# Will this change to a Trainium2 kernel pass its check?

The kernel runs 3 model parts in a row (gptneo, yuan, nllbd) on the 8 cores of one Trainium2 chip. It is written with Tile and Bass and kept as a source tree under src/, which a build step joins into one file. The check builds it, runs it in the instruction-level simulator with the race detector on, and compares the outputs with a reference. The source before the change passes.

## The change

~~~diff
--- a/src/common/arena.py
+++ b/src/common/arena.py
@@ -22,7 +22,9 @@
         ("p0", [128, 128], F32), ("p1", [128, 128], F32), ("pn", [128, 256], BF16), ("pt", [128, 256], BF16),
         ("pd", [128, 8, 256], BF16),
     )),
-    (E, 8192, (("y1_all", [128, 16, 70], F32),)),
+    (E, 8192, (
+        ("all_x1", [128, 8, 70], F32), ("parts_z", [128, 8, 128], BF16), ("all_z", [128, 8, 128], BF16),
+    )),
     (E + 8192, 16384, (("spread", [128, 8, 1024], BF16),)),
     (D, 24576, (("pick", [8, 8, 128], BF16), ("causal", [128, 128], BF16))),
     (E + 8192, 16384, (
@@ -40,20 +42,21 @@
         ("p3", [128, 2, 384], BF16), ("inv3", [128, 2, 128], BF16), ("pt3", [128, 2, 384], BF16),
         ("shift3", [128, 2], F32), ("tot3", [128, 2], F32), ("mixt3", [128, 128], BF16), ("mixtc", [128, 128], BF16),
         ("own_x2", [128, 128], F32), ("msg_x2", [128, 70], F32), ("msg_x3", [128, 70], F32),
-        ("own_x3", [128, 128], F32), ("x_own3", [128, 64], F32), ("hidt3", [128, 512], BF16),
-        ("part3", [128, 8, 128], BF16), ("y2", [128, 128], BF16),
+        ("own_x3", [128, 128], F32), ("hidt3", [128, 512], BF16),
+        ("part3", [128, 8, 128], BF16), ("y2", [128, 128], BF16), ("z", [128, 128], BF16),
     )),
     (E + 24576, END - E - 24576, (
         ("ident", [128, 128], BF16), ("perm", [128, 128], BF16), ("unperm", [128, 128], BF16), ("ones", [1, 128], BF16),
         ("mhalf", [128, 1], F32), ("spare", [128, 1], F32), ("own8", [128, 8], F32),
         ("gb", [128, 32], F32), ("b_down", [1, 256], BF16), ("g_next", [1, 256], BF16), ("g_next32", [128, 2], F32),
         ("stats", [128, 4, 6], F32), ("mv", [128, 2], F32), ("rstd", [128, 1], F32), ("y0", [128, 256], BF16),
-        ("msg0", [128, 129], F32), ("msgs0", [128, 8, 129], F32), ("y0_all", [128, 8, 256], BF16),
-        ("w_o", [128, 16, 256], BF16), ("turns", [1, 192], BF16), ("cos", [128, 128], F32), ("sin", [128, 64], F32),
+        ("msg0", [128, 129], F32), ("msgs0", [128, 8, 129], F32), ("y0_all", [128, 2, 1024], BF16),
+        ("w_o", [128, 2, 2048], BF16), ("turns", [1, 192], BF16), ("cos", [128, 128], F32), ("sin", [128, 64], F32),
         ("ms", [128, 1], F32), ("rs", [128, 1], F32), ("rsq", [128, 1], F32), ("q16", [128, 256], BF16),
         ("v16", [128, 256], BF16), ("s_new", [128, 2], F32), ("p_new", [128, 2], F32), ("shift", [128, 2], F32),
         ("sum", [128, 2], F32), ("tot", [128, 2], F32), ("diag0", [128, 128], BF16), ("diag1", [128, 128], BF16),
-        ("mixt", [128, 256], BF16), ("mixes", [128, 8, 256], BF16), ("y1", [128, 2, 70], F32),
+        ("mixt", [128, 256], BF16), ("part_x", [128, 8, 128], BF16), ("part_z", [128, 8, 128], BF16),
+        ("parts_x", [128, 8, 128], BF16), ("msg_x1", [128, 70], F32),
         ("gb3f", [128, 6, 8], F32), ("own3t", [128, 6], F32), ("up3t", [128, 4], F32), ("kct", [128, 384], BF16),
         ("vc", [128, 384], BF16), ("own3", [6, 128], BF16), ("cols3", [3, 128], BF16), ("up3", [4, 128], BF16),
     )),
--- a/src/common/banks.py
+++ b/src/common/banks.py
@@ -12,11 +12,13 @@
     "qt": (2,),
     "scores": (0, 1),
     "mix": (2,),
-    "y1": (3,),
+    "out": (6, 7, 0, 1),
+    "x": (3,),
     "turn3": (6, 7),
     "proj": (0, 1, 2),
     "scores_own": (3, 0),
     "weights": (6, 7),
+    "z": (4,),
     "mix3": (1,),
     "mem": (6, 7),
     "merge": (4,),
--- a/src/common/exchange.py
+++ b/src/common/exchange.py
@@ -2,6 +2,8 @@
 SENT = 16
 def gather(k, out, src, sem):
     k.pool.remote_dma_broadcast_einops(out, src, k.sem[sem], k.sem["sent"], repeat="R p c -> S p R c")
+def gather_halves(k, out, src, sem):
+    k.pool.remote_dma_broadcast_einops(out, src, k.sem[sem], k.sem["sent"], repeat="R p h c -> S p h R c")
 def gather_rows(k, out, src, sem):
     pattern = "R (j t) c -> S (R j) t c"
     k.pool.remote_dma_broadcast_einops(out, src, k.sem[sem], k.sem["sent"], repeat=pattern, sizes={"t": 8})
--- a/src/common/pe.py
+++ b/src/common/pe.py
@@ -7,7 +7,7 @@
         mm = k.pe.transpose(bank[:, n * 128 : n * 128 + 128], tile, k.at["ident"][:, :])
     return mm
 def warm(k, count):
-    rhs = k.at["w_o"][:, 0:2, :].rearrange("p t n -> p (t n)")
+    rhs = k.at["w_o"][:, 0, 0:512]
     for _ in range(count):
         k.pe.matmul(k.psum["awake"][0][:, :], k.at["ident"][:, :], rhs)
 
--- /dev/null
+++ b/src/common/reduce.py
@@ -0,0 +1,6 @@
+from src.common import exchange, pe
+def total(k, out, extra, unit, parts, arrived):
+    pe.chain(k, out, extra, stop=False)
+    k.pe.wait_ge(k.sem[arrived], exchange.ALL)
+    return pe.chain(k, out, [(unit, parts[:, r, :]) for r in range(8)], start=False)
+
--- a/src/gptneo/config.py
+++ b/src/gptneo/config.py
@@ -1,6 +1,5 @@
 WIDTH, HIDDEN, TOKENS = 2048, 8192, 128
 OWN = HIDDEN // 8
-COLS = WIDTH // 8
 EPS = 1e-05
 X_LOADS = 0
 UP_LOADS = 1
@@ -10,6 +9,5 @@
     "gptneo_w_up": (None, ("core_a", "core_b", "hbm")),
     "gptneo_b_up": (("core_a", "core_b", "hbm"),),
     "gptneo_w_down": (("core_a", "core_b", "hbm"), None),
-    "gptneo_b_down": (("core_a", "core_b", "hbm"),),
 }
 
--- a/src/gptneo/down.py
+++ b/src/gptneo/down.py
@@ -16,9 +16,9 @@
                 mm.then_inc(sem["down_pe"], 1)
     for n in range(4):
         engine, done = ((k.act, sem["down_act"]), (k.dve, sem["down_dve"]))[n % 2]
-        out = at["part"][:, 2 * n : 2 * n + 2, :].rearrange("p a c -> p (a c)")
+        out = at["part"][:, n % 2 * 4 : n % 2 * 4 + 4, n // 2 * 128 : n // 2 * 128 + 128]
         engine.wait_ge(sem["down_pe"], n + 1)
-        evac.copy(k, engine, out, k.psum["down1"][n][:, :]).then_inc(done, 1)
+        evac.copy(k, engine, out, k.psum["down1"][n][:, :].rearrange("p (s c) -> p s c", s=4)).then_inc(done, 1)
     k.pool.wait_ge(sem["down_act"], 2)
     k.pool.wait_ge(sem["down_dve"], 2)
     exchange.scatter(k, at["parts"][:, :, :], at["part"][:, :, :], "got_parts")
--- a/src/gptneo/finish.py
+++ b/src/gptneo/finish.py
@@ -1,14 +1,12 @@
-from src.common import exchange
+from src.common import exchange, reduce
 from src.common.names import ACT, BF16, OP
+from src.gptneo.load import OWN
 def emit(k):
     at, sem = k.at, k.sem
     acc = k.psum["y0"][0][:, 0:256]
-    k.pe.wait_ge(sem["x_own"], 16)
-    k.pe.matmul(acc, at["perm"][:, :], at["x_own"][:, :], start=True, stop=False)
-    k.pe.matmul(acc, at["ones"][:, :], at["b_down"][:, :], start=False, stop=False)
-    k.pe.wait_ge(sem["got_parts"], exchange.ALL)
-    for r in range(8):
-        mm = k.pe.matmul(acc, at["perm"][:, :], at["parts"][:, r, :], start=False, stop=r == 7)
+    k.pe.wait_ge(sem["own"], 16 * OWN)
+    extra = [(at["perm"][:, :], at["x_own"][:, :]), (at["ones"][:, :], at["b_down"][:, :])]
+    mm = reduce.total(k, acc, extra, at["perm"][:, :], at["parts"], "got_parts")
     mm.then_inc(sem["sum_pe"], 1)
     k.dve.wait_ge(sem["sum_pe"], 1)
     k.dve.tensor_copy(at["y0"][:, :], acc).then_inc(sem["sum_dve"], 1)
--- a/src/gptneo/load.py
+++ b/src/gptneo/load.py
@@ -1,6 +1,5 @@
 from concourse import bass
-from src.gptneo import config
-SMALL = 3
+SMALL = 1
 def up(k):
     w = k.ins["gptneo_w_up"][:, :].rearrange("(t p) n -> p t n", p=128)
     out = [(k.at["x"][:, :], k.ins["gptneo_x"][:, :], None)]
@@ -15,13 +14,13 @@
         (k.at["gb_rows"][16:32, :], b.rearrange("(t p) -> t p", p=128)),
     ]
 def small(k):
-    return [
-        (k.at["b_up"][:, :], k.ins["gptneo_b_up"][:].unsqueeze(0)),
-        (k.at["b_down"][:, :], k.ins["gptneo_b_down"][:].unsqueeze(0)),
-        (k.at["g_next"][:, :], k.ins["yuan_g_a"][:].unsqueeze(0)),
-    ]
+    return [(k.at["b_up"][:, :], k.ins["gptneo_b_up"][:].unsqueeze(0))]
+OWN = 6
 def own_columns(k):
     k.core = k.pool.partition_id()
-    cols = bass.ds(k.core * config.COLS, config.COLS)
-    k.pool.dma_start(k.at["x_own"][:, :], k.ins["gptneo_x"][:, cols]).then_inc(k.sem["x_own"], 16)
+    rows = [(n, k.ins[source][:].unsqueeze(0)) for n, source in (("b_down", "gptneo_b_down"), ("g_next", "yuan_g_a"))]
+    for half in range(2):
+        cols, place = bass.ds(k.core * 128 + 1024 * half, 128), slice(128 * half, 128 * half + 128)
+        for n, src in [("x_own", k.ins["gptneo_x"][:, :]), *rows]:
+            k.pool.dma_start(k.at[n][:, place], src[:, cols]).then_inc(k.sem["own"], 16)
 
--- a/src/gptneo/plan.py
+++ b/src/gptneo/plan.py
@@ -1,5 +1,5 @@
 SEMAPHORES = (
-    "rows", "small", "x_own",
+    "rows", "small", "own",
     "n1_dve", "n1_pe", "n1_act",
     "up_pe", "up_act",
     "down_pe", "down_act", "down_dve",
--- a/src/nllbd/finish.py
+++ b/src/nllbd/finish.py
@@ -1,13 +1,11 @@
-from src.common import bias, exchange, pe
+from src.common import bias, exchange, pe, reduce
 from src.common.names import OP
 def emit(k):
     at, sem = k.at, k.sem
     acc = k.psum["y2"][0][:, 0:128]
-    pe.chain(k, acc, [bias.along_columns(k, at["cols3"], 2, slice(0, 128))], stop=False)
+    extra = [bias.along_columns(k, at["cols3"], 2, slice(0, 128))]
     pe.warm(k, 7)
-    k.pe.wait_ge(sem["got_parts3"], exchange.ALL)
-    pairs = [(at["ident"][:, :], at["parts3"][:, r, :]) for r in range(8)]
-    pe.chain(k, acc, pairs, start=False).then_inc(sem["fin_pe"], 1)
+    reduce.total(k, acc, extra, at["ident"][:, :], at["parts3"], "got_parts3").then_inc(sem["fin_pe"], 1)
     k.dve.wait_ge(sem["fin_pe"], 1)
     k.dve.tensor_tensor(at["y2"][:, :], acc, at["own_x3"][:, :], OP.add).then_inc(sem["fin_dve"], 1)
     k.pool.wait_ge(sem["fin_dve"], 1)
--- a/src/nllbd/load.py
+++ b/src/nllbd/load.py
@@ -1,4 +1,3 @@
-from concourse import bass
 from src.nllbd import config
 def small(k):
     vec = lambda n: k.ins[f"nllbd_{n}"][:]
@@ -24,7 +23,4 @@
     up, down = tiles(k, "w_up"), k.ins["nllbd_w_down"][:, :].rearrange("(t p) n -> p t n", p=128)
     loads = out(k, "w_co", ("got_x2", 16)) + [(k.at["w_up3"][:, t : t + 4, :], up[:, t : t + 4, :], None) for t in (0, 4)]
     return loads + [(k.at["w_down3"][:, t : t + 2, :], down[:, t : t + 2, :], None) for t in (0, 2)]
-def own_columns(k):
-    words = k.at["y1_all"][:, :, :].rearrange("p n c -> p (n c)")
-    k.pool.dma_start(k.at["x_own3"][:, :], words[:, bass.ds(k.core * 70, 64)]).then_inc(k.sem["own3"], 16)
 
--- a/src/nllbd/merge.py
+++ b/src/nllbd/merge.py
@@ -6,8 +6,7 @@
     at, sem, acc, i = k.at, k.sem, k.psum["merge"][0][:, 0:128], config.O_LOADS[u]
     pairs = [bias.along_columns(k, at["cols3"], u, slice(0, 128))]
     if u == 0:
-        k.pe.wait_ge(sem["own3"], 16)
-        pairs.append((at["ident"][:, :], at["x_own3"][:, :].bitcast(BF16)))
+        pairs.append((at["ident"][:, :], at["msg_x1"][:, 0:64].bitcast(BF16)))
     pe.chain(k, acc, pairs, stop=False)
     k.pe.wait_ge(sem[f"ring{i % RING}"], LOAD * (i // RING + 1))
     k.pe.wait_ge(sem[arrived], exchange.ALL)
--- a/src/nllbd/plan.py
+++ b/src/nllbd/plan.py
@@ -1,5 +1,5 @@
 SEMAPHORES = (
-    "small3", "own3",
+    "small3",
     "pick", "causal",
     "ln", "ln_pe", "ln_act", "ln_dve",
     "proj_pe", "proj_act", "proj_dve",
@@ -8,13 +8,13 @@
     "merge_pe", "merge",
     "mlp_pe", "mlp_act", "mlp_dve", "fin_pe", "fin_dve",
     "got_mix3", "got_x2", "got_mixc", "got_x3", "got_parts3", "got_y2",
-    "att_done", "att_sent", "y2_here", "mlp_done",
+    "att_done", "att_sent", "z_here", "y2_here", "mlp_done",
 )
 SHARED = "ident", "mhalf", "w_o", "pick", "gb3f", "cols3", "own_x2"
 NORM = "h3", "ht3", "mv3", "rstd3"
 ATTENTION = (
-    "y1_all", "own3t", "causal", "kct", "vc", "w_att", "qkt", "qct", "v3", "p3", "inv3", "pt3", "shift3", "tot3", "mixt3",
-    "mixes3", "x_own3", "msg_x2", "all_x2", "w_o3", "mem", "memt", "w_ck", "w_cv",
+    "all_x1", "msg_x1", "unperm", "part_z", "parts_z", "own3t", "causal", "kct", "vc", "w_att", "qkt", "qct", "v3", "p3", "inv3", "pt3", "shift3", "tot3", "mixt3",
+    "mixes3", "msg_x2", "all_x2", "w_o3", "mem", "memt", "w_ck", "w_cv",
 )
 MLP = (
     "up3t", "mixesc", "own_x3", "msg_x3", "all_x3", "hidt3", "part3", "y2", "parts3",
@@ -26,7 +26,8 @@
     banks = [b[:, :] for b in k.bank]
     return {
         (k.sem["att_done"], 1): whole(k, (*SHARED, *NORM, *ATTENTION)) + banks,
-        (k.sem["att_sent"], 1): whole(k, ("mixtc", "mixesc")),
+        (k.sem["att_sent"], 1): whole(k, ("mixtc", "mixesc", "y0", "z")),
+        (k.sem["z_here"], 1): whole(k, ("all_z",)),
     }
 def mlp_done(k):
     rest = whole(k, (*SHARED, *NORM, *MLP)) + [b[:, :] for b in k.bank]
--- a/src/schedule.py
+++ b/src/schedule.py
@@ -7,7 +7,7 @@
 from src.nllbd import load as nllbd_load
 from src.nllbd import norm as nllbd_norm
 from src.nllbd import vectors as nllbd_vectors
-from src.yuan import keys, output, project, rotate, scores, soft, values, vectors
+from src.yuan import keys, output, partial, project, rotate, scores, soft, values, vectors
 from src.yuan import config as yuan
 from src.yuan import load as yuan_load
 def gptneo_layer(k):
@@ -18,7 +18,7 @@
     stream.feed(k, 0, load.up(k) + load.down(k))
     stream.feed(k, yuan.KEY_LOADS[0], keys_values[:12], ahead=4)
     stream.feed(k, yuan.W_LOADS, w_qk, ahead=4)
-    stream.feed(k, yuan.KEY_LOADS[12], keys_values[12:])
+    stream.feed(k, yuan.KEY_LOADS[12], keys_values[12:] + yuan_load.w_o(k))
     stream.feed(k, nllbd.ATT_LOADS, [load for i in range(3) for load in nllbd_load.projection(k, i)])
     consts.make(k)
     k.act.wait_ge(k.sem["boot"], consts.BOOT)
@@ -44,8 +44,8 @@
     rotate.emit(k)
     bias.make(k)
     consts.causal(k, nllbd.NEG)
-    stream.batch(k, "w_o", yuan_load.w_o(k), k.pool)
-    exchange.gather(k, k.at["y0_all"][:, :, :], k.at["y0"][:, :], "got_y0")
+    halves = k.at["y0_all"][:, :, :].rearrange("p h (r c) -> p h r c", r=8)
+    exchange.gather_halves(k, halves, k.at["y0"][:, :].rearrange("p (h c) -> p h c", h=2), "got_y0")
     first = yuan.EARLY[1]
     for n in range(32):
         if first + n < 32:
@@ -53,13 +53,14 @@
         scores.emit(k, n)
     soft.emit(k)
     values.emit(k)
-    output.emit(k)
+    partial.emit(k)
+    output.hand_over(k)
 def attention(k):
     at, sem = k.at, k.sem
     stream.feed(k, nllbd.ATT_LOADS + 3, nllbd_load.attention(k))
-    nllbd_load.own_columns(k)
     k.pe.wait_ge(sem["causal"], 2)
-    nllbd_norm.emit(k, 0, at["y1_all"], "got_y1")
+    nllbd_norm.emit(k, 0, at["all_x1"], "got_x1")
+    output.scatter_rest(k)
     nllbd_project.own(k)
     k.pe.wait_ge(sem["proj_act"], 2)
     k.pe.wait_ge(sem["proj_dve"], 1)
@@ -68,8 +69,9 @@
         at["mixt3"][:, :], at["mixes3"][:, :, :], "got_mix3",
     )
     memory.turn(k)
-    pe.warm(k, 2)
+    output.rest(k)
     merge.emit(k, 0, at["mixes3"], "got_mix3")
+    output.gather_rest(k)
     memory.keys(k)
     pe.warm(k, 2)
     k.pe.wait_ge(sem["got_x2"], exchange.ALL)
@@ -85,8 +87,11 @@
     )
     pe.warm(k, 8)
     k.dve.nop().then_inc(sem["att_done"], 1)
-    k.pool.wait_ge(sem["sent"], 8 * exchange.SENT)
+    k.pool.wait_ge(sem["sent"], 10 * exchange.SENT)
     k.pool.nop().then_inc(sem["att_sent"], 1)
+    k.act.wait_ge(sem["got_z"], exchange.ALL)
+    k.act.clobber_nop([k.act.lower_ap(at["all_z"][:, :, :])])
+    k.act.nop().then_inc(sem["z_here"], 1)
 def mlp_half(k):
     at, sem = k.at, k.sem
     stream.feed(k, nllbd.O_LOADS[1], nllbd_load.mlp(k))
@@ -100,7 +105,7 @@
     k.sp.wait_ge(sem["got_y2"], exchange.ALL)
     k.sp.clobber_nop([k.sp.lower_ap(at["y2_all"][:, :, :])])
     k.sp.nop().then_inc(sem["y2_here"], 1)
-    k.pool.wait_ge(sem["sent"], 11 * exchange.SENT)
+    k.pool.wait_ge(sem["sent"], 13 * exchange.SENT)
     k.pool.nop().then_inc(sem["mlp_done"], 1)
 def run(k):
     with k.tc.tile_critical(name="gptneo_yuan", no_gpsimd_drain=True):
@@ -108,14 +113,16 @@
         yuan_layer(k)
         pe.warm(k, 10)
         k.pool.wait_ge(k.sem["sent"], 5 * exchange.SENT)
-        for name in ("y0", "y1"):
-            k.sp.wait_ge(k.sem["got_" + name], exchange.ALL)
-            k.sp.clobber_nop([k.sp.lower_ap(k.at[name + "_all"][:, :, :])])
+        for arrived, name in (("got_y0", "y0_all"), ("got_x1", "all_x1")):
+            k.sp.wait_ge(k.sem[arrived], exchange.ALL)
+            k.sp.clobber_nop([k.sp.lower_ap(k.at[name][:, :, :])])
     with k.tc.tile_critical(name="attention", done=plan.attention_done(k)):
         attention(k)
     for f in range(4):
         k.sp.dma_start(k.outs[0][f::4, :], k.flat("y0_all")[32 * f : 32 * f + 32, :])
-    k.sp.dma_start(k.outs[1][:, :].rearrange("p (n c) -> p n c", n=16), k.at["y1_all"][:, :, 0:64].bitcast(BF16))
+    x = k.at["all_x1"][:, :, 0:64].bitcast(BF16)
+    k.sp.dma_start(k.outs[1][:, 0:1024].rearrange("p (r c) -> p r c", r=8), x)
+    k.act.dma_start(k.outs[1][:, 1024:2048], k.flat("all_z"))
     k.tc.no_sync_barrier()
     with k.tc.tile_critical(sync_engine=DVE, name="mlp", done=plan.mlp_done(k)):
         mlp_half(k)
--- a/src/yuan/config.py
+++ b/src/yuan/config.py
@@ -1,20 +1,19 @@
 from src.gptneo.config import END_LOADS
 WIDTH, HEADS, DEPTH, PAST = 2048, 2, 128, 128
-COLS = WIDTH // 8
 EPS, SCALE = 1e-06, 0.088388348
 EARLY = 14, 24
-KEY_LOADS = (*range(END_LOADS, END_LOADS + 12), *range(END_LOADS + 16, END_LOADS + 20))
+KEY_LOADS = (*range(END_LOADS, END_LOADS + 12), *range(END_LOADS + 20, END_LOADS + 24))
 W_LOADS = END_LOADS + 12
-VALUE_LOADS = END_LOADS + 20
-LAST_LOADS = END_LOADS + 36
+VALUE_LOADS = END_LOADS + 24
+O_LOADS = END_LOADS + 40
+LAST_LOADS = END_LOADS + 42
 EIGHT = ("core_a", "core_b", "hbm")
 SHARDS = {
-    "yuan_g_a": (EIGHT,),
     "yuan_w_q": (None, EIGHT),
     "yuan_w_k": (None, EIGHT),
     "yuan_w_v": (None, EIGHT),
     "yuan_k_past": (None, EIGHT, None, None),
     "yuan_v_past": (None, EIGHT, None, None),
-    "yuan_w_o": (None, EIGHT),
+    "yuan_w_o": (EIGHT, None),
 }
 
--- a/src/yuan/load.py
+++ b/src/yuan/load.py
@@ -1,8 +1,9 @@
 def blocks(past):
     return past[:, :, :, :].rearrange("(g f) h (p r) e -> (f h p) g (r e)", f=4, r=8)
 def projection(k, c):
-    src = k.ins["yuan_w_" + "qkv"[c]][:, :].rearrange("(r p i) n -> p r (i n)", p=128, i=2)
-    return [(k.at["w_qkv"][:, c, r : r + 4, :], src[:, r : r + 4, :]) for r in (0, 4)]
+    src = k.ins["yuan_w_" + "qkv"[c]][:, :].rearrange("(a r q i) n -> a q r (i n)", a=2, q=64, i=2)
+    place = k.at["w_qkv"][:, c, :, :]
+    return [(place[64 * a : 64 * a + 64, r : r + 4, :], src[a, :, r : r + 4, :]) for r in (0, 4) for a in (0, 1)]
 def keys(k):
     past, gates = blocks(k.ins["yuan_k_past"]), {0: ("up_pe", 2), 16: ("down_pe", 4)}
     return [(k.at["kv"][:, n : n + 2, :], past[:, n : n + 2, :], gates.get(n)) for n in range(0, 32, 2)]
@@ -13,6 +14,6 @@
     cos, sin = k.ins["yuan_cos"][0:1, :], k.ins["yuan_sin"][0:1, :]
     return [(k.at["turns"][:, 64 * i : 64 * i + 64], src) for i, src in enumerate((cos, cos, sin))]
 def w_o(k):
-    src = k.ins["yuan_w_o"][:, :].rearrange("(t p) n -> p t n", p=128)
-    return [(k.at["w_o"][:, t : t + 4, :], src[:, t : t + 4, :]) for t in (0, 4, 8, 12)]
+    src = k.ins["yuan_w_o"][:, :].rearrange("(h p) n -> p h n", h=2)
+    return [(k.at["w_o"][:, h, :], src[:, h, :], None) for h in range(2)]
 
--- a/src/yuan/output.py
+++ b/src/yuan/output.py
@@ -1,27 +1,28 @@
-from src.common import exchange, pe
-from src.common.names import ACT, BF16
-def emit(k):
-    at, sem = k.at, k.sem
-    k.pool.wait_ge(sem["mix_act"], 1)
-    exchange.gather(k, at["mixes"][:, :, :], at["mixt"][:, :], "got_mix")
-    k.pe.wait_ge(sem["w_o"], 16 * 4)
-    k.pe.wait_ge(sem["qkv_act"], 1)
-    acc = k.psum["y1"][0][:, 0:256]
-    k.pe.matmul(acc, at["unperm"][:, :], at["y0"][:, :], start=True, stop=False)
+from src.common import evac, exchange, pe, reduce
+from src.common.names import BF16
+def hand_over(k):
+    at, sem, acc = k.at, k.sem, k.psum["x"][0][:, 0:128]
     pe.warm(k, 8)
-    k.pe.wait_ge(sem["got_mix"], exchange.ALL)
-    for t in range(16):
-        mm = k.pe.matmul(
-            acc, at["mixes"][:, t // 2, t % 2 * 128 : t % 2 * 128 + 128], at["w_o"][:, t, :], start=False, stop=t == 15
-        )
-    mm.then_inc(sem["o_pe"], 1)
-    k.act.wait_ge(sem["o_pe"], 1)
-    y1 = at["y1"][:, :, 0:64].bitcast(BF16)
-    k.act.activation(y1, acc.rearrange("p (n c) -> p n c", n=2), ACT.Copy).then_inc(sem["o_act"], 1)
-    k.dve.wait_ge(sem["o_act"], 1)
-    for n in range(2):
-        k.dve.bn_stats(at["y1"][:, n, 64:70], y1[:, n, :]).then_inc(sem["o_act"], 1)
-    k.pool.wait_ge(sem["o_act"], 3)
-    flat = [at[name][:, :, :].rearrange("p n c -> p (n c)") for name in ("y1_all", "y1")]
-    exchange.gather(k, flat[0].rearrange("p (r c) -> p r c", r=8), flat[1], "got_y1")
+    extra = [(at["unperm"][:, :], at["y0"][:, 0:128])]
+    reduce.total(k, acc, extra, at["ident"][:, :], at["parts_x"], "got_parts_x").then_inc(sem["x_pe"], 1)
+    x = at["msg_x1"][:, 0:64].bitcast(BF16)
+    k.dve.wait_ge(sem["x_pe"], 1)
+    evac.copy(k, k.dve, x, acc).then_inc(sem["x_dve"], 1)
+    k.dve.wait_ge(sem["x_dve"], 1)
+    k.dve.bn_stats(at["msg_x1"][:, 64:70], x).then_inc(sem["x_dve"], 1)
+    k.pool.wait_ge(sem["x_dve"], 2)
+    exchange.gather(k, at["all_x1"][:, :, :], at["msg_x1"][:, :], "got_x1")
+def scatter_rest(k):
+    k.pool.wait_ge(k.sem["o_act"], 2)
+    k.pool.wait_ge(k.sem["o_dve"], 2)
+    exchange.scatter(k, k.at["parts_z"][:, :, :], k.at["part_z"][:, :, :], "got_parts_z")
+def rest(k):
+    at, sem, acc = k.at, k.sem, k.psum["z"][0][:, 0:128]
+    extra = [(at["unperm"][:, :], at["y0"][:, 128:256])]
+    reduce.total(k, acc, extra, at["ident"][:, :], at["parts_z"], "got_parts_z").then_inc(sem["z_pe"], 1)
+    k.act.wait_ge(sem["z_pe"], 1)
+    evac.copy(k, k.act, at["z"][:, :], acc).then_inc(sem["z_act"], 1)
+def gather_rest(k):
+    k.pool.wait_ge(k.sem["z_act"], 1)
+    exchange.gather(k, k.at["all_z"][:, :, :], k.at["z"][:, :], "got_z")
 
--- /dev/null
+++ b/src/yuan/partial.py
@@ -0,0 +1,22 @@
+from src.common import evac, exchange
+from src.common.names import LOAD, RING
+from src.yuan import config
+def emit(k):
+    at, sem = k.at, k.sem
+    for i in (config.O_LOADS, config.O_LOADS + 1):
+        k.pe.wait_ge(sem[f"ring{i % RING}"], LOAD * (i // RING + 1))
+    k.pe.wait_ge(sem["mix_act"], 1)
+    for n, bank in enumerate(k.psum["out"]):
+        for h in range(2):
+            mix, w = at["mixt"][:, h * 128 : h * 128 + 128], at["w_o"][:, h, n * 512 : n * 512 + 512]
+            mm = k.pe.matmul(bank[:, :], mix, w, start=h == 0, stop=h == 1)
+        mm.then_inc(sem["o_pe"], 1)
+    for n, bank in enumerate(k.psum["out"]):
+        engine, done = ((k.act, sem["o_act"]), (k.dve, sem["o_dve"]))[n % 2]
+        out = k.flat(("part_x", "part_z")[n // 2])[:, n % 2 * 512 : n % 2 * 512 + 512]
+        engine.wait_ge(sem["o_pe"], n + 1)
+        evac.copy(k, engine, out, bank[:, :]).then_inc(done, 1)
+    k.pool.wait_ge(sem["o_act"], 1)
+    k.pool.wait_ge(sem["o_dve"], 1)
+    exchange.scatter(k, at["parts_x"][:, :, :], at["part_x"][:, :, :], "got_parts_x")
+
--- a/src/yuan/plan.py
+++ b/src/yuan/plan.py
@@ -1,10 +1,11 @@
 SEMAPHORES = (
-    "cos", "w_v", "w_o",
+    "cos", "w_v",
     "kt_pe", "kt_act", "kt_dve",
     "rms", "qkv_pe", "qkv_act",
     "rot_dve", "qt_pe",
     "sc_pe", "soft_dve", "soft_act",
-    "pv_pe", "mix_act", "o_pe", "o_act",
-    "got_mix", "got_y1",
+    "pv_pe", "mix_act",
+    "o_pe", "o_act", "o_dve", "x_pe", "x_dve", "z_pe", "z_act",
+    "got_parts_x", "got_x1", "got_parts_z", "got_z",
 )
 
--- a/src/yuan/project.py
+++ b/src/yuan/project.py
@@ -17,11 +17,11 @@
     for t in range(16):
         xt = at["msgs0"][:, t // 2, t % 2 * 64 : t % 2 * 64 + 64].bitcast(BF16)
         for c in range(3):
-            i = config.W_LOADS + 2 * c + t // 8
             if t % 8 == 0 and c == 2:
-                k.pe.wait_ge(sem["w_v"], 16 * 2)
+                k.pe.wait_ge(sem["w_v"], 16 * 4)
             elif t % 8 == 0:
-                k.pe.wait_ge(sem[f"ring{i % RING}"], LOAD * (i // RING + 1))
+                for i in range(config.W_LOADS + 4 * c + t // 4, config.W_LOADS + 4 * c + t // 4 + 2):
+                    k.pe.wait_ge(sem[f"ring{i % RING}"], LOAD * (i // RING + 1))
             w = at["w_qkv"][:, c, t // 2, t % 2 * 256 : t % 2 * 256 + 256]
             mm = k.pe.matmul(k.psum["qkv"][c][:, 0:256], xt, w, start=t == 0, stop=t == 15)
             if t == 15:
~~~

## Review

The diff moves several tiles in src/common/arena.py: all_x1, parts_z and all_z replace y1_all at offset E, and the last region grows part_x, part_z, parts_x and msg_x1. Which tiles share those offsets, and what size has each region?

~~~text
$ cat -n src/common/arena.py | sed -n '1,80p'
1	from math import prod
2	from src.common.names import BF16, F32
3	BASE, END = 16512, 229344
4	A = BASE
5	B = A + 65536
6	D = B + 65536
7	E = D + 24576
8	LANES = (
9	    (A, 65536, (("w_up", [128, 16, 1024], BF16), ("w_down", [128, 8, 2048], BF16))),
10	    (B, 2048, (("gb3", [6, 1024], BF16),)),
11	    (B + 32768, 1024, (("gb_rows", [32, 128], BF16), ("x_own", [128, 256], BF16))),
12	    (B + 40960, 24576, (
13	        ("x", [128, 2048], BF16), ("h", [128, 2048], BF16), ("ht", [128, 16, 128], BF16), ("hidt", [128, 8, 128], BF16),
14	        ("part", [128, 8, 256], BF16), ("parts", [128, 8, 256], BF16), ("b_up", [1, 1024], BF16),
15	    )),
16	    (B + 40960, 512, (("y0sq", [128, 256], BF16),)),
17	    (A, 65536, (("kv", [128, 32, 1024], BF16),)),
18	    (B, 65536, (("kt", [128, 32, 1024], BF16),)),
19	    (D, 24576, (("w_qkv", [128, 3, 8, 512], BF16),)),
20	    (E, 8192, tuple((f"turn{i}", [128, 256], F32) for i in (1, 2, 3, 4))),
21	    (E, 8192, (
22	        ("p0", [128, 128], F32), ("p1", [128, 128], F32), ("pn", [128, 256], BF16), ("pt", [128, 256], BF16),
23	        ("pd", [128, 8, 256], BF16),
24	    )),
25	    (E, 8192, (("y1_all", [128, 16, 70], F32),)),
26	    (E + 8192, 16384, (("spread", [128, 8, 1024], BF16),)),
27	    (D, 24576, (("pick", [8, 8, 128], BF16), ("causal", [128, 128], BF16))),
28	    (E + 8192, 16384, (
29	        ("mixes3", [128, 8, 128], BF16), ("mixesc", [128, 8, 128], BF16), ("parts3", [128, 8, 128], BF16),
30	        ("all_x2", [128, 8, 70], F32), ("all_x3", [128, 8, 70], F32), ("y2_all", [128, 8, 128], BF16),
31	    )),
32	    (B, 65536, (
33	        ("w_att", [128, 4, 8, 128], BF16), ("w_o3", [128, 8, 128], BF16), ("w_co3", [128, 8, 128], BF16),
34	        ("w_up3", [128, 8, 512], BF16), ("w_down3", [128, 4, 1024], BF16),
35	    )),
36	    (A, 65536, (
37	        ("mem", [128, 3, 1024], BF16), ("memt", [128, 8, 384], BF16), ("w_ck", [128, 8, 128], BF16),
38	        ("w_cv", [128, 8, 128], BF16), ("h3", [128, 1024], BF16), ("ht3", [128, 8, 128], BF16), ("mv3", [128, 2], F32),
39	        ("rstd3", [128, 1], F32), ("qkt", [128, 256], BF16), ("qct", [128, 128], BF16), ("v3", [128, 128], BF16),
40	        ("p3", [128, 2, 384], BF16), ("inv3", [128, 2, 128], BF16), ("pt3", [128, 2, 384], BF16),
41	        ("shift3", [128, 2], F32), ("tot3", [128, 2], F32), ("mixt3", [128, 128], BF16), ("mixtc", [128, 128], BF16),
42	        ("own_x2", [128, 128], F32), ("msg_x2", [128, 70], F32), ("msg_x3", [128, 70], F32),
43	        ("own_x3", [128, 128], F32), ("x_own3", [128, 64], F32), ("hidt3", [128, 512], BF16),
44	        ("part3", [128, 8, 128], BF16), ("y2", [128, 128], BF16),
45	    )),
46	    (E + 24576, END - E - 24576, (
47	        ("ident", [128, 128], BF16), ("perm", [128, 128], BF16), ("unperm", [128, 128], BF16), ("ones", [1, 128], BF16),
48	        ("mhalf", [128, 1], F32), ("spare", [128, 1], F32), ("own8", [128, 8], F32),
49	        ("gb", [128, 32], F32), ("b_down", [1, 256], BF16), ("g_next", [1, 256], BF16), ("g_next32", [128, 2], F32),
50	        ("stats", [128, 4, 6], F32), ("mv", [128, 2], F32), ("rstd", [128, 1], F32), ("y0", [128, 256], BF16),
51	        ("msg0", [128, 129], F32), ("msgs0", [128, 8, 129], F32), ("y0_all", [128, 8, 256], BF16),
52	        ("w_o", [128, 16, 256], BF16), ("turns", [1, 192], BF16), ("cos", [128, 128], F32), ("sin", [128, 64], F32),
53	        ("ms", [128, 1], F32), ("rs", [128, 1], F32), ("rsq", [128, 1], F32), ("q16", [128, 256], BF16),
54	        ("v16", [128, 256], BF16), ("s_new", [128, 2], F32), ("p_new", [128, 2], F32), ("shift", [128, 2], F32),
55	        ("sum", [128, 2], F32), ("tot", [128, 2], F32), ("diag0", [128, 128], BF16), ("diag1", [128, 128], BF16),
56	        ("mixt", [128, 256], BF16), ("mixes", [128, 8, 256], BF16), ("y1", [128, 2, 70], F32),
57	        ("gb3f", [128, 6, 8], F32), ("own3t", [128, 6], F32), ("up3t", [128, 4], F32), ("kct", [128, 384], BF16),
58	        ("vc", [128, 384], BF16), ("own3", [6, 128], BF16), ("cols3", [3, 128], BF16), ("up3", [4, 128], BF16),
59	    )),
60	)
61	def spots():
62	    out = {}
63	    for base, room, tensors in LANES:
64	        at = base
65	        for name, shape, dtype in tensors:
66	            out[name] = (at, shape, dtype)
67	            at += -(-prod(shape[1:]) * (4 if dtype == F32 else 2) // 32) * 32
68	        assert at <= base + room, (tensors[0][0], at - base, room)
69	    return out
70	def place(nc, name, offset, shape, dtype):
71	    return nc.alloc_sbuf_tensor_at(name, shape, dtype, offset=offset)
~~~

The arena lines have y1_all at E; the diff puts all_x1, parts_z and all_z there, over p0, p1, pn, pt and pd. Also, b_down and g_next leave the small batch for the own semaphore, and z shares bank 4 with merge. Which lines in src use g_next, b_down, the small semaphore, w_o, warm and merge?

~~~text
$ grep -rnE 'g_next|b_down|\"small\"|SMALL|\"w_o\"|warm\(|merge|x_own|\"z_act\"|own_columns' src
src/gptneo/config.py:13:    "gptneo_b_down": (("core_a", "core_b", "hbm"),),
src/gptneo/plan.py:2:    "rows", "small", "x_own",
src/gptneo/up.py:3:from src.gptneo.load import SMALL
src/gptneo/up.py:19:    k.pe.wait_ge(sem["small"], 16 * SMALL)
src/gptneo/finish.py:6:    k.pe.wait_ge(sem["x_own"], 16)
src/gptneo/finish.py:7:    k.pe.matmul(acc, at["perm"][:, :], at["x_own"][:, :], start=True, stop=False)
src/gptneo/finish.py:8:    k.pe.matmul(acc, at["ones"][:, :], at["b_down"][:, :], start=False, stop=False)
src/gptneo/finish.py:30:            at["g_next32"][:, i : i + 1], None, op0=OP.mult,
src/gptneo/load.py:3:SMALL = 3
src/gptneo/load.py:20:        (k.at["b_down"][:, :], k.ins["gptneo_b_down"][:].unsqueeze(0)),
src/gptneo/load.py:21:        (k.at["g_next"][:, :], k.ins["yuan_g_a"][:].unsqueeze(0)),
src/gptneo/load.py:23:def own_columns(k):
src/gptneo/load.py:26:    k.pool.dma_start(k.at["x_own"][:, :], k.ins["gptneo_x"][:, cols]).then_inc(k.sem["x_own"], 16)
src/nllbd/norm.py:13:    pe.warm(k, (7, 0, 7)[u])
src/nllbd/config.py:12:COLUMNS = ("b_o", "b_co", "b_down")
src/nllbd/config.py:15:    **{f"nllbd_{n}": (None, EIGHT) for n in ("w_q", "w_k", "w_v", "w_o", "w_cq", "w_ck", "w_cv", "w_co", "w_up")},
src/nllbd/merge.py:6:    at, sem, acc, i = k.at, k.sem, k.psum["merge"][0][:, 0:128], config.O_LOADS[u]
src/nllbd/merge.py:10:        pairs.append((at["ident"][:, :], at["x_own3"][:, :].bitcast(BF16)))
src/nllbd/merge.py:15:    pe.chain(k, acc, [(mixes[:, r, :], w[:, r, :]) for r in range(8)], start=False).then_inc(sem["merge_pe"], 1)
src/nllbd/merge.py:17:    k.dve.wait_ge(sem["merge_pe"], u + 1)
src/nllbd/merge.py:19:        k.dve.tensor_copy(kept[:, :], acc).then_inc(sem["merge"], 1)
src/nllbd/merge.py:21:        k.dve.tensor_tensor(kept[:, :], acc, at["own_x2"][:, :], OP.add).then_inc(sem["merge"], 1)
src/nllbd/merge.py:22:    k.dve.wait_ge(sem["merge"], done + 1)
src/nllbd/merge.py:23:    k.dve.bn_stats(msg[:, 64:70], kept[:, :]).then_inc(sem["merge"], 1)
src/nllbd/merge.py:24:    k.act.wait_ge(sem["merge"], done + 1)
src/nllbd/merge.py:25:    k.act.activation(msg[:, 0:64].bitcast(BF16), kept[:, :], ACT.Copy).then_inc(sem["merge"], 1)
src/nllbd/merge.py:26:    k.pool.wait_ge(sem["merge"], done + 3)
src/nllbd/plan.py:8:    "merge_pe", "merge",
src/nllbd/plan.py:13:SHARED = "ident", "mhalf", "w_o", "pick", "gb3f", "cols3", "own_x2"
src/nllbd/plan.py:17:    "mixes3", "x_own3", "msg_x2", "all_x2", "w_o3", "mem", "memt", "w_ck", "w_cv",
src/nllbd/vectors.py:4:from src.nllbd.load import SMALL
src/nllbd/vectors.py:8:    k.pe.wait_ge(sem["small3"], 16 * SMALL)
src/nllbd/finish.py:7:    pe.warm(k, 7)
src/nllbd/attend.py:12:    pe.warm(k, 3 + u)
src/nllbd/load.py:11:SMALL = 16
src/nllbd/load.py:22:    return projection(k, 3) + memory(k) + out(k, "w_o")
src/nllbd/load.py:27:def own_columns(k):
src/nllbd/load.py:29:    k.pool.dma_start(k.at["x_own3"][:, :], words[:, bass.ds(k.core * 70, 64)]).then_inc(k.sem["own3"], 16)
src/schedule.py:4:from src.nllbd import attend, memory, merge, mlp, plan, project as nllbd_project
src/schedule.py:15:    stream.batch(k, "small", load.small(k), k.act)
(66 lines in all)
~~~

up.py:19 waits on small and finish.py:6 on x_own; finish.py:30 uses g_next32. The bank list and all warm calls were not complete in those lines. How does src/schedule.py order the bootstrap, the vector work that makes g_next32, the own-column loads and the memory, merge and warm steps?

~~~text
$ cat -n src/schedule.py | sed -n '1,80p'
1	from src.common import bias, consts, exchange, pe, stream
2	from src.common.names import ACT, BF16, DVE
3	from src.gptneo import down, finish, load, norm, up
4	from src.nllbd import attend, memory, merge, mlp, plan, project as nllbd_project
5	from src.nllbd import config as nllbd
6	from src.nllbd import finish as nllbd_finish
7	from src.nllbd import load as nllbd_load
8	from src.nllbd import norm as nllbd_norm
9	from src.nllbd import vectors as nllbd_vectors
10	from src.yuan import keys, output, project, rotate, scores, soft, values, vectors
11	from src.yuan import config as yuan
12	from src.yuan import load as yuan_load
13	def gptneo_layer(k):
14	    stream.batch(k, "rows", load.rows(k), k.act)
15	    stream.batch(k, "small", load.small(k), k.act)
16	    keys_values = yuan_load.keys(k) + yuan_load.values(k)
17	    w_qk = [(*pair, None) for c in range(2) for pair in yuan_load.projection(k, c)]
18	    stream.feed(k, 0, load.up(k) + load.down(k))
19	    stream.feed(k, yuan.KEY_LOADS[0], keys_values[:12], ahead=4)
20	    stream.feed(k, yuan.W_LOADS, w_qk, ahead=4)
21	    stream.feed(k, yuan.KEY_LOADS[12], keys_values[12:])
22	    stream.feed(k, nllbd.ATT_LOADS, [load for i in range(3) for load in nllbd_load.projection(k, i)])
23	    consts.make(k)
24	    k.act.wait_ge(k.sem["boot"], consts.BOOT)
25	    consts.table(k, ACT.Gelu_apprx_tanh)
26	    norm.emit(k)
27	    stream.batch(k, "cos", yuan_load.small(k), k.pool)
28	    stream.batch(k, "small3", nllbd_load.small(k), k.pool)
29	    load.own_columns(k)
30	    consts.later(k)
31	    up.emit(k)
32	    consts.table(k, ACT.Exp)
33	    down.emit(k)
34	    stream.batch(k, "w_v", yuan_load.projection(k, 2), k.act)
35	    vectors.emit(k)
36	    nllbd_vectors.emit(k)
37	    for n in range(yuan.EARLY[0]):
38	        keys.emit(k, n)
39	    finish.emit(k)
40	    for n in range(yuan.EARLY[0], yuan.EARLY[1]):
41	        keys.emit(k, n)
42	def yuan_layer(k):
43	    project.emit(k)
44	    rotate.emit(k)
45	    bias.make(k)
46	    consts.causal(k, nllbd.NEG)
47	    stream.batch(k, "w_o", yuan_load.w_o(k), k.pool)
48	    exchange.gather(k, k.at["y0_all"][:, :, :], k.at["y0"][:, :], "got_y0")
49	    first = yuan.EARLY[1]
50	    for n in range(32):
51	        if first + n < 32:
52	            keys.emit(k, first + n)
53	        scores.emit(k, n)
54	    soft.emit(k)
55	    values.emit(k)
56	    output.emit(k)
57	def attention(k):
58	    at, sem = k.at, k.sem
59	    stream.feed(k, nllbd.ATT_LOADS + 3, nllbd_load.attention(k))
60	    nllbd_load.own_columns(k)
61	    k.pe.wait_ge(sem["causal"], 2)
62	    nllbd_norm.emit(k, 0, at["y1_all"], "got_y1")
63	    nllbd_project.own(k)
64	    k.pe.wait_ge(sem["proj_act"], 2)
65	    k.pe.wait_ge(sem["proj_dve"], 1)
66	    attend.emit(
67	        k, 0, at["qkt"][:, 0:128], at["qkt"][:, 128:256], [at["v3"]], nllbd_vectors.own(k, "b_v"),
68	        at["mixt3"][:, :], at["mixes3"][:, :, :], "got_mix3",
69	    )
70	    memory.turn(k)
71	    pe.warm(k, 2)
72	    merge.emit(k, 0, at["mixes3"], "got_mix3")
73	    memory.keys(k)
74	    pe.warm(k, 2)
75	    k.pe.wait_ge(sem["got_x2"], exchange.ALL)
76	    memory.values(k)
77	    nllbd_norm.emit(k, 1, at["all_x2"], "got_x2")
78	    nllbd_project.cross(k)
79	    k.pe.wait_ge(sem["proj_act"], 3)
80	    k.pe.wait_ge(sem["mem_act"], 4)
~~~

In src/schedule.py vectors.emit at line 35 runs before finish.emit at line 39, which holds the diff's wait on own; the diff's load.py now puts g_next under own. Does src/yuan/vectors.py read g_next, and behind which semaphore wait?

~~~text
$ cat -n src/yuan/vectors.py | sed -n '1,40p'
1	from src.common import vectors
2	from src.gptneo.load import SMALL
3	def emit(k):
4	    at, sem = k.at, k.sem
5	    k.pe.wait_ge(sem["small"], 16 * SMALL)
6	    k.pe.wait_ge(sem["cos"], 48)
7	    k.pe.wait_ge(sem["down_act"], 2)
8	    vectors.spread(k, k.psum["turns"][0][:, 0:192], at["turns"][:, :])
9	    for i in range(2):
10	        mm = vectors.columns(k, k.psum["turns"][0][:, 192 + i : 193 + i], at["g_next"], 2, i)
11	    mm.then_inc(sem["vec_pe"], 1)
12	    k.dve.wait_ge(sem["vec_pe"], 1)
13	    k.dve.tensor_copy(at["cos"][:, :], k.psum["turns"][0][:, 0:128]).then_inc(sem["vec_dve"], 1)
14	    k.dve.tensor_copy(at["sin"][:, :], k.psum["turns"][0][:, 128:192]).then_inc(sem["vec_dve"], 1)
15	    k.dve.tensor_copy(at["g_next32"][:, :], k.psum["turns"][0][:, 192:194]).then_inc(sem["vec_dve"], 1)
~~~

vectors.py:5 has the PE wait on small, 16 times SMALL, and lines 9-10 use g_next; with the diff SMALL is 1 and g_next arrives under own. Does vectors.columns read the tile on PE, and do any definitions of columns, spread, later, batch or drain add another wait?

~~~text
$ grep -rnE 'def |wait_ge|drain|in_order|k\.pool\.|dma_start|matmul' src/common
src/common/bias.py:1:def make(k):
src/common/bias.py:2:    k.pool.wait_ge(k.sem["qkv_pe"], 3)
src/common/bias.py:3:    k.pool.tensor_copy(
src/common/bias.py:6:def along_columns(k, rows, i, cols):
src/common/bias.py:9:def along_partitions(k, rows, i, cols):
src/common/kit.py:4:    def __init__(self, tc, ins, outs):
src/common/kit.py:14:    def bf16(self, name, i=0):
src/common/kit.py:16:    def flat(self, name):
src/common/arena.py:61:def spots():
src/common/arena.py:70:def place(nc, name, offset, shape, dtype):
src/common/stream.py:2:def feed(k, first, loads, ahead=6):
src/common/stream.py:5:            k.sp.wait_ge(k.sem[gate[0]], gate[1])
src/common/stream.py:7:            k.sp.wait_ge(k.sem[f"ring{(i - ahead) % RING}"], LOAD * ((i - ahead) // RING + 1))
src/common/stream.py:8:        k.sp.dma_start(dst, src).then_inc(k.sem[f"ring{i % RING}"], LOAD)
src/common/stream.py:9:def batch(k, sem, loads, engine):
src/common/stream.py:11:        engine.dma_start(dst, src).then_inc(k.sem[sem], 16)
src/common/evac.py:2:def copy(k, engine, out, tile):
src/common/evac.py:4:def affine(k, engine, out, tile, gain, bias):
src/common/evac.py:8:def plus(k, engine, out, tile, bias):
src/common/evac.py:12:def relu(k, engine, out, tile, bias):
src/common/consts.py:3:def make(k):
src/common/consts.py:5:    k.pool.memset(at["ident"][:, :], 1.0).then_inc(boot, 1)
src/common/consts.py:6:    k.pool.wait_ge(boot, 1)
src/common/consts.py:7:    k.pool.affine_select(
src/common/consts.py:11:    k.pool.memset(at["mhalf"][:, :], -0.5).then_inc(boot, 1)
src/common/consts.py:12:    k.pool.memset(at["ones"][:, :], 1.0).then_inc(boot, 1)
src/common/consts.py:13:    k.pool.wait_ge(boot, 4)
src/common/consts.py:15:    k.pool.tensor_copy(at["perm"][:, :].rearrange(fg, f=4), unit.rearrange(gf, f=4)).then_inc(boot, 1)
src/common/consts.py:16:    k.pool.tensor_copy(at["unperm"][:, :].rearrange(gf, f=4), unit.rearrange(fg, f=4)).then_inc(boot, 1)
src/common/consts.py:17:def later(k):
src/common/consts.py:20:    k.dve.wait_ge(k.sem["boot"], BOOT)
src/common/consts.py:24:def causal(k, neg):
src/common/consts.py:26:    k.pool.memset(mask[:, :], 0.0).then_inc(k.sem["causal"], 1)
src/common/consts.py:27:    k.pool.wait_ge(k.sem["causal"], 1)
src/common/consts.py:28:    k.pool.affine_select(
src/common/consts.py:31:    k.pool.wait_ge(k.sem["causal"], 2)
src/common/consts.py:32:def table(k, func):
src/common/vectors.py:1:def columns(k, out, row, step, i):
src/common/vectors.py:3:    return k.pe.matmul(out, row[:, i::step], k.at["ident"][0:n, 0:n])
src/common/vectors.py:4:def spread(k, out, row):
(64 lines in all)
~~~

The preceding lines showed PE reaching g_next behind the small, cos and down_act waits. The diff's finish.py adds a wait on own after that point. Does src hold any other reader, wait or increment of own or of x_own, under a quoted name, that could order the g_next load earlier?

~~~text
$ grep -rnE '[\"'"'"']own[\"'"'"']|[\"'"'"']x_own[\"'"'"']|g_next|[\"'"'"']cos[\"'"'"']|[\"'"'"']vec_pe[\"'"'"']|[\"'"'"']down_act[\"'"'"']' src
src/gptneo/down.py:18:        engine, done = ((k.act, sem["down_act"]), (k.dve, sem["down_dve"]))[n % 2]
src/gptneo/down.py:22:    k.pool.wait_ge(sem["down_act"], 2)
src/gptneo/plan.py:2:    "rows", "small", "x_own",
src/gptneo/plan.py:5:    "down_pe", "down_act", "down_dve",
src/gptneo/finish.py:6:    k.pe.wait_ge(sem["x_own"], 16)
src/gptneo/finish.py:7:    k.pe.matmul(acc, at["perm"][:, :], at["x_own"][:, :], start=True, stop=False)
src/gptneo/finish.py:30:            at["g_next32"][:, i : i + 1], None, op0=OP.mult,
src/gptneo/load.py:21:        (k.at["g_next"][:, :], k.ins["yuan_g_a"][:].unsqueeze(0)),
src/gptneo/load.py:26:    k.pool.dma_start(k.at["x_own"][:, :], k.ins["gptneo_x"][:, cols]).then_inc(k.sem["x_own"], 16)
src/nllbd/vectors.py:13:    vectors.columns(k, bank[:, 56:60], at["up3"], 1, 0).then_inc(sem["vec_pe"], 1)
src/nllbd/vectors.py:14:    k.dve.wait_ge(sem["vec_pe"], 2)
src/schedule.py:27:    stream.batch(k, "cos", yuan_load.small(k), k.pool)
src/common/arena.py:11:    (B + 32768, 1024, (("gb_rows", [32, 128], BF16), ("x_own", [128, 256], BF16))),
src/common/arena.py:49:        ("gb", [128, 32], F32), ("b_down", [1, 256], BF16), ("g_next", [1, 256], BF16), ("g_next32", [128, 2], F32),
src/common/arena.py:52:        ("w_o", [128, 16, 256], BF16), ("turns", [1, 192], BF16), ("cos", [128, 128], F32), ("sin", [128, 64], F32),
src/common/semaphores.py:9:    "vec_pe", "vec_dve",
src/yuan/plan.py:2:    "cos", "w_v", "w_o",
src/yuan/vectors.py:6:    k.pe.wait_ge(sem["cos"], 48)
src/yuan/vectors.py:7:    k.pe.wait_ge(sem["down_act"], 2)
src/yuan/vectors.py:10:        mm = vectors.columns(k, k.psum["turns"][0][:, 192 + i : 193 + i], at["g_next"], 2, i)
src/yuan/vectors.py:11:    mm.then_inc(sem["vec_pe"], 1)
src/yuan/vectors.py:12:    k.dve.wait_ge(sem["vec_pe"], 1)
src/yuan/vectors.py:13:    k.dve.tensor_copy(at["cos"][:, :], k.psum["turns"][0][:, 0:128]).then_inc(sem["vec_dve"], 1)
src/yuan/vectors.py:15:    k.dve.tensor_copy(at["g_next32"][:, :], k.psum["turns"][0][:, 192:194]).then_inc(sem["vec_dve"], 1)
src/yuan/rotate.py:7:    cos = at["cos"][:, :].unsqueeze(1).broadcast_to([128, 2, 128])
~~~

The greps showed vectors.columns at src/common/vectors.py:3 as a PE matmul on the row, and no wait on own ahead of src/yuan/vectors.py:10, so that hazard stands. A second one is bank 4, that the diff gives to z beside merge. What does the bank table show for merge and the warm bank?

~~~text
$ cat -n src/common/banks.py | sed -n '1,40p'
1	PLAN = {
2	    "gain1": (4,),
3	    "turn1": (0, 1, 2, 3),
4	    "hid1": (4, 5),
5	    "down1": (0, 1, 2, 3),
6	    "turns": (2,),
7	    "columns": (3,),
8	    "y0": (0,),
9	    "y0t": (1,),
10	    "keys": (4, 5, 6, 7),
11	    "qkv": (3, 0, 1),
12	    "qt": (2,),
13	    "scores": (0, 1),
14	    "mix": (2,),
15	    "y1": (3,),
16	    "turn3": (6, 7),
17	    "proj": (0, 1, 2),
18	    "scores_own": (3, 0),
19	    "weights": (6, 7),
20	    "mix3": (1,),
21	    "mem": (6, 7),
22	    "merge": (4,),
23	    "mem_keys": (2,),
24	    "mem_values": (0,),
25	    "scores_mem": (3, 2),
26	    "hid3": (0, 1),
27	    "down3": (2, 3),
28	    "y2": (6,),
29	    "awake": (5,),
30	}
~~~

For the g_next hazard from src/yuan/vectors.py:10 and src/gptneo/load.py, what do the library and chip pages say of a race?

~~~text
$ grep -rnE '[Rr]ace|unwritten|uninit' docs
(library or docs, not printed)
~~~

Bank 4 is merge's at src/common/banks.py:22, and the diff puts z there too; 5 is the warm bank. Does src/nllbd/merge.py put a wait on PE between the z sum, read by ACT in the diff, and merge's first write to bank 4?

~~~text
$ cat -n src/nllbd/merge.py | sed -n '1,30p'
1	from src.common import bias, exchange, pe
2	from src.common.names import ACT, BF16, LOAD, OP, RING
3	from src.nllbd import config
4	STEPS = 3
5	def emit(k, u, mixes, arrived):
6	    at, sem, acc, i = k.at, k.sem, k.psum["merge"][0][:, 0:128], config.O_LOADS[u]
7	    pairs = [bias.along_columns(k, at["cols3"], u, slice(0, 128))]
8	    if u == 0:
9	        k.pe.wait_ge(sem["own3"], 16)
10	        pairs.append((at["ident"][:, :], at["x_own3"][:, :].bitcast(BF16)))
11	    pe.chain(k, acc, pairs, stop=False)
12	    k.pe.wait_ge(sem[f"ring{i % RING}"], LOAD * (i // RING + 1))
13	    k.pe.wait_ge(sem[arrived], exchange.ALL)
14	    w = at[("w_o3", "w_co3")[u]]
15	    pe.chain(k, acc, [(mixes[:, r, :], w[:, r, :]) for r in range(8)], start=False).then_inc(sem["merge_pe"], 1)
16	    kept, msg, done = at[f"own_x{u + 2}"], at[f"msg_x{u + 2}"], STEPS * u
17	    k.dve.wait_ge(sem["merge_pe"], u + 1)
18	    if u == 0:
19	        k.dve.tensor_copy(kept[:, :], acc).then_inc(sem["merge"], 1)
20	    else:
21	        k.dve.tensor_tensor(kept[:, :], acc, at["own_x2"][:, :], OP.add).then_inc(sem["merge"], 1)
22	    k.dve.wait_ge(sem["merge"], done + 1)
23	    k.dve.bn_stats(msg[:, 64:70], kept[:, :]).then_inc(sem["merge"], 1)
24	    k.act.wait_ge(sem["merge"], done + 1)
25	    k.act.activation(msg[:, 0:64].bitcast(BF16), kept[:, :], ACT.Copy).then_inc(sem["merge"], 1)
26	    k.pool.wait_ge(sem["merge"], done + 3)
27	    exchange.gather(k, at[f"all_x{u + 2}"][:, :, :], msg[:, :], f"got_x{u + 2}")
~~~

src/nllbd/merge.py:11 writes columns 0:128 of bank 4 and lines 6-11 put no z_act wait ahead of it, so the z read by ACT stays unordered too. For this one and g_next, which lines of lib say how the simulator reports a race or an uninitialized read?

~~~text
$ grep -rnE '[Rr]ace_?( )?([Dd]etect|[Cc]ondition|[Cc]heck)|[Dd]ata race|[Uu]ninit' lib/concourse
(library or docs, not printed)
~~~

The grep pointed to lib/concourse/race_detector.pyi, lines 41-54 for the race exceptions and 112-141 for the detector and a completion rule on descriptors. Do lines 112 to 172 say whether a DMA counts as complete through its own semaphore, which decides the g_next read?

~~~text
$ cat -n lib/concourse/race_detector.pyi | sed -n '112,172p'
(library or docs, not printed)
~~~

The cos batch is issued before own_columns in src/schedule.py, so its count proves nothing of g_next. The diff loads w_o through the ring: where does src call warm and name w_o, before or after its load?

~~~text
$ grep -rnE 'warm\(|[\"'"'"']w_o[\"'"'"']|O_LOADS|LAST_LOADS|^RING|^LOAD|RING =|LOAD =' src
src/nllbd/norm.py:13:    pe.warm(k, (7, 0, 7)[u])
src/nllbd/config.py:1:from src.yuan.config import LAST_LOADS
src/nllbd/config.py:5:ATT_LOADS = LAST_LOADS
src/nllbd/config.py:6:MEM_LOADS = LAST_LOADS + 4
src/nllbd/config.py:7:O_LOADS = LAST_LOADS + 7, LAST_LOADS + 8
src/nllbd/config.py:8:UP_LOADS = LAST_LOADS + 9
src/nllbd/config.py:9:DOWN_LOADS = LAST_LOADS + 11
src/nllbd/config.py:15:    **{f"nllbd_{n}": (None, EIGHT) for n in ("w_q", "w_k", "w_v", "w_o", "w_cq", "w_ck", "w_cv", "w_co", "w_up")},
src/nllbd/merge.py:6:    at, sem, acc, i = k.at, k.sem, k.psum["merge"][0][:, 0:128], config.O_LOADS[u]
src/nllbd/plan.py:13:SHARED = "ident", "mhalf", "w_o", "pick", "gb3f", "cols3", "own_x2"
src/nllbd/finish.py:7:    pe.warm(k, 7)
src/nllbd/attend.py:12:    pe.warm(k, 3 + u)
src/nllbd/load.py:22:    return projection(k, 3) + memory(k) + out(k, "w_o")
src/schedule.py:47:    stream.batch(k, "w_o", yuan_load.w_o(k), k.pool)
src/schedule.py:71:    pe.warm(k, 2)
src/schedule.py:74:    pe.warm(k, 2)
src/schedule.py:86:    pe.warm(k, 8)
src/schedule.py:92:    stream.feed(k, nllbd.O_LOADS[1], nllbd_load.mlp(k))
src/schedule.py:94:    pe.warm(k, 8)
src/schedule.py:109:        pe.warm(k, 10)
src/common/arena.py:52:        ("w_o", [128, 16, 256], BF16), ("turns", [1, 192], BF16), ("cos", [128, 128], F32), ("sin", [128, 64], F32),
src/common/names.py:5:RING, LOAD = 8, 16
src/common/pe.py:9:def warm(k, count):
src/common/pe.py:10:    rhs = k.at["w_o"][:, 0:2, :].rearrange("p t n -> p (t n)")
src/build.py:155:LOADED = {}
src/yuan/config.py:9:LAST_LOADS = END_LOADS + 36
src/yuan/output.py:7:    k.pe.wait_ge(sem["w_o"], 16 * 4)
src/yuan/output.py:11:    pe.warm(k, 8)
src/yuan/output.py:15:            acc, at["mixes"][:, t // 2, t % 2 * 128 : t % 2 * 128 + 128], at["w_o"][:, t, :], start=False, stop=t == 15
src/yuan/plan.py:2:    "cos", "w_v", "w_o",
src/yuan/load.py:17:    return [(k.at["w_o"][:, t : t + 4, :], src[:, t : t + 4, :]) for t in (0, 4, 8, 12)]
~~~

The grep showed no warm call before output, where the old w_o wait stood; the diff's partial.py waits for both w_o loads before hand_over warms, so w_o is closed. Two hazards remain without an ordering wait: g_next at src/yuan/vectors.py:10, and z against merge in bank 4. Does the check report a data race?

## Verdict

1. The change splits Yuan's output into halves x and z, row-shards w_o, and moves b_down and g_next from the small batch to four of the six Pool DMAs that increment own.
2. Before, src/yuan/vectors.py:5 waited for small at 16 * 3, which covered g_next, read by PE at line 10. Now SMALL is 1 and small covers b_up alone. The cos batch (schedule.py:27) is issued before own_columns (line 29), so its count proves nothing of g_next. down_act comes from ACT's copies. The PE wait on own is in finish.emit, line 39, after vectors.emit, line 35. The DMA write and the PE read of g_next are unordered: this likely fires.
3. The z sum uses bank 4, columns 0:128. ACT copies it after z_pe. PE then enters merge.emit, whose bank is also 4 (banks.py:22), and merge.py:11 writes those columns. Only Pool waits on z_act in the diff, so PE can overwrite columns that ACT is reading: this likely fires as well.
4. w_o: warm calls come after the ring waits of partial.py, so this is closed. The last arena lane stays within its room by the listed shapes: likely no memory error.
5. Open: the E lane, where all_x1, parts_z and all_z overlie pt and pd; its readers were not opened.
6. The weightiest risk is g_next, with the earliest unordered read. The data are likely in place in time, but nothing proves it, so the detector likely reports a data race.

Forecast: data race.

## The check

~~~text
tile_stack_gptneo_yuan_nllbd.py: 47 modules, 1214 lines
E   concourse.bass_interp.WorkerRaceCondition: Worker process crashed during simulation: 1 (exit code 1), 2 (exit code 1), 3 (exit code 1), 4 (exit code 1), 5 (exit code 1), 6 (exit code 1), 7 (exit code 1), 8 (exit code 1)
E   Worker 1 raised bass_rust.RaceCondition: Single-core race (core 0)
E   READ(timed_kernel/g_next_171) without proper synchronization with prior op WRITE(timed_kernel/g_next_171) that updates own to 48, but this READ only waited on own >= 0. The prior op is SDMA packets on SWDGE queue 0 (qPoolDynamic) engines 0,1,2,3,4,5,6,7,8,9,10,11,12,13,14,15 (#21 on engine 0).
E   Prior Instruction I-451 :  PL DMACopy out=[dt.bfloat16@timed_kernel/g_next_171_set:[[256, 1], [8, 16], [1, 8]], R64[Pool_bcreg0_lo:Pool_bcreg0_hi]] in=[dt.bfloat16@yuan_g_a_set:R[Pool_tmp_2624][[8, 16], [1, 1], [1, 8]], R64[Pool_bcreg0_lo:Pool_bcreg0_hi]] queue=qPoolDynamic mode=Copy oob_is_err=True cce_op=AluOpType.bypass single_packet=False ant_dge_precooked=False  update:S[own]+=16 layer=timed_kernel
E   Current Instruction I-699 :  PE Matmult out=[dt.float32@bank2_set+192:[[512, 128], [1, 1]]] in=[dt.bfloat16@timed_kernel/ident_162_set:[[128, 1], [1, 1]], dt.bfloat16@timed_kernel/g_next_171_set:[[256, 1], [2, 128]]] start_tensor_calc=True stop_tensor_calc=True tile_size=(32, 128) tile_position=(0, 0)  layer=timed_kernel
E   Prior WRITE AP: PhysicalAccessPattern(ap=[[256, 1], [8, 16], [1, 8]], offset=0, dtype=dt.bfloat16, dynamic_ap_info=None, memref='timed_kernel/g_next_171', memsetref='timed_kernel/g_next_171_set', shape_register=None, bass_ap=None)
E   Current READ AP: PhysicalAccessPattern(ap=[[256, 1], [2, 128]], offset=0, dtype=dt.bfloat16, dynamic_ap_info=None, memref='timed_kernel/g_next_171', memsetref='timed_kernel/g_next_171_set', shape_register=None, bass_ap=None)
E   Shadow view of prior WRITE:336
E   Shadow view of current READ:358
E   Prior Instruction Traceback:
E     File "test_sim_stack_gptneo_yuan_nllbd.py", line 1161, in test_tile_stack_gptneo_yuan_nllbd
E       _rtest()
E     File "test_sim_stack_gptneo_yuan_nllbd.py", line 867, in test_tile_stack_gptneo_yuan_nllbd
E       _ret = tile_stack_gptneo_yuan_nllbd_kernel(tc, ins, outs)
E     File "src/main.py:13, in tile_stack_gptneo_yuan_nllbd_kernel
E       schedule__run(k)
E     File "src/schedule.py:112, in schedule__run
E       schedule__gptneo_layer(k)
E     File "src/schedule.py:29, in schedule__gptneo_layer
E       gptneo_load__own_columns(k)
E     File "src/gptneo/load.py:25, in gptneo_load__own_columns
E       k.pool.dma_start(k.at[n][:, place], src[:, cols]).then_inc(k.sem["own"], 16)
E   Current Instruction Traceback:
E     File "test_sim_stack_gptneo_yuan_nllbd.py", line 1161, in test_tile_stack_gptneo_yuan_nllbd
E       _rtest()
E     File "test_sim_stack_gptneo_yuan_nllbd.py", line 867, in test_tile_stack_gptneo_yuan_nllbd
E       _ret = tile_stack_gptneo_yuan_nllbd_kernel(tc, ins, outs)
E     File "src/main.py:13, in tile_stack_gptneo_yuan_nllbd_kernel
E       schedule__run(k)
E     File "src/schedule.py:112, in schedule__run
E       schedule__gptneo_layer(k)
E     File "src/schedule.py:35, in schedule__gptneo_layer
E       yuan_vectors__emit(k)
E     File "src/yuan/vectors.py:10, in yuan_vectors__emit
E       mm = common_vectors__columns(k, k.psum["turns"][0][:, 192 + i : 193 + i], at["g_next"], 2, i)
E     File "src/common/vectors.py:3, in common_vectors__columns
E       return k.pe.matmul(out, row[:, i::step], k.at["ident"][0:n, 0:n])
E   caused by RuntimeError: in instruction I-699: OpDebugInfo(OpDebugInfoData { op_name: None, tensorizer_id: None, filename: Some("tile_stack_gptneo_yuan_nllbd.py"), lineno: Some(609), bass_funcname: Some("common_vectors__columns"), kernel_name: Some("test_tile_stack_gptneo_yuan_nllbd:timed_kernel"), 
E   (The other workers' errors are in this exception's `raised`, and on stderr.)
1 failed
~~~

## Finding the cause

The detector names the g_next read at src/yuan/vectors.py:10 with no wait on own, as the first hazard said. The second hazard, z beside merge in bank 4, was not reached by this run. How does src/common/kit.py turn the bank numbers of src/common/banks.py into PSUM memory?

~~~text
$ cat -n src/common/kit.py | sed -n '1,40p'
1	from concourse import mybir
2	from src.common import arena, banks, names, semaphores
3	class Kit:
4	    def __init__(self, tc, ins, outs):
5	        self.tc, self.nc, self.ins, self.outs = tc, tc.nc, ins, outs
6	        self.pe, self.act, self.dve = tc.nc.tensor, tc.nc.scalar, tc.nc.vector
7	        self.pool, self.sp = tc.nc.gpsimd, tc.nc.sync
8	        self.x_axis = mybir.AxisListType.X
9	        self.sem = {n: tc.alloc_semaphore(n, fresh=True) for n in semaphores.ALL}
10	        self.bank = [tc.nc.alloc_psum_tensor(f"bank{i}", [128, 512], names.F32) for i in range(8)]
11	        self.psum = {n: [self.bank[i] for i in numbers] for n, numbers in banks.PLAN.items()}
12	        self.core = None
13	        self.at = {n: arena.place(tc.nc, n, *spot) for n, spot in arena.spots().items()}
14	    def bf16(self, name, i=0):
15	        return self.psum[name][i][:, :].bitcast(names.BF16)
16	    def flat(self, name):
17	        return self.at[name][:, :, :].rearrange("p a c -> p (a c)")
~~~

src/common/kit.py:10-11 maps a bank number straight to one PSUM tensor, so z and merge are the same bank. Does pe.chain in src/common/pe.py, which both the z sum and merge call, contain a wait of its own?

~~~text
$ cat -n src/common/pe.py | sed -n '1,30p'
1	def chain(k, out, pairs, start=True, stop=True, **how):
2	    for n, (lhst, rhs) in enumerate(pairs):
3	        mm = k.pe.matmul(out, lhst, rhs, start=start and n == 0, stop=stop and n == len(pairs) - 1, **how)
4	    return mm
5	def transposes(k, bank, tiles):
6	    for n, tile in enumerate(tiles):
7	        mm = k.pe.transpose(bank[:, n * 128 : n * 128 + 128], tile, k.at["ident"][:, :])
8	    return mm
9	def warm(k, count):
10	    rhs = k.at["w_o"][:, 0, 0:512]
11	    for _ in range(count):
12	        k.pe.matmul(k.psum["awake"][0][:, :], k.at["ident"][:, :], rhs)
~~~

src/yuan/output.py in the changed tree fills z, and merge follows it. Do the changed lines of src hold any wait on z_act, z_pe or own beyond the ones in the diff?

~~~text
$ grep -rnE 'z_act|z_pe|\"own\"|OWN|SMALL' src
src/gptneo/down.py:7:        i = config.DOWN_LOADS + j
src/gptneo/config.py:2:OWN = HIDDEN // 8
src/gptneo/config.py:6:DOWN_LOADS = 9
src/gptneo/plan.py:2:    "rows", "small", "own",
src/gptneo/up.py:3:from src.gptneo.load import SMALL
src/gptneo/up.py:19:    k.pe.wait_ge(sem["small"], 16 * SMALL)
src/gptneo/finish.py:3:from src.gptneo.load import OWN
src/gptneo/finish.py:7:    k.pe.wait_ge(sem["own"], 16 * OWN)
src/gptneo/load.py:2:SMALL = 1
src/gptneo/load.py:18:OWN = 6
src/gptneo/load.py:25:            k.pool.dma_start(k.at[n][:, place], src[:, cols]).then_inc(k.sem["own"], 16)
src/nllbd/config.py:9:DOWN_LOADS = LAST_LOADS + 11
src/nllbd/config.py:11:OWN = ("b_q", "b_k", "b_v", "b_cq", "b_ck", "b_cv")
src/nllbd/config.py:16:    **{f"nllbd_{n}": (EIGHT,) for n in (*OWN, *COLUMNS, "b_up")},
src/nllbd/mlp.py:25:    for i in range(config.DOWN_LOADS, config.DOWN_LOADS + 2):
src/nllbd/vectors.py:4:from src.nllbd.load import SMALL
src/nllbd/vectors.py:8:    k.pe.wait_ge(sem["small3"], 16 * SMALL)
src/nllbd/vectors.py:19:        i = config.OWN.index(n)
src/nllbd/vectors.py:24:    i = config.OWN.index(name)
src/nllbd/load.py:7:    out += [(k.at["own3"][i : i + 1, :], vec(n).unsqueeze(0)) for i, n in enumerate(config.OWN)]
src/nllbd/load.py:10:SMALL = 16
src/yuan/output.py:22:    reduce.total(k, acc, extra, at["ident"][:, :], at["parts_z"], "got_parts_z").then_inc(sem["z_pe"], 1)
src/yuan/output.py:23:    k.act.wait_ge(sem["z_pe"], 1)
src/yuan/output.py:24:    evac.copy(k, k.act, at["z"][:, :], acc).then_inc(sem["z_act"], 1)
src/yuan/output.py:26:    k.pool.wait_ge(k.sem["z_act"], 1)
src/yuan/plan.py:8:    "o_pe", "o_act", "o_dve", "x_pe", "x_dve", "z_pe", "z_act",
src/yuan/vectors.py:2:from src.gptneo.load import SMALL
src/yuan/vectors.py:5:    k.pe.wait_ge(sem["small"], 16 * SMALL)
~~~

The grep showed that z_act is waited on by Pool alone, at src/yuan/output.py:26, and that own is waited on at src/gptneo/finish.py:7; pe.chain has no wait. This patch treats the named g_next cause: does the check then pass, or stop at bank 4?

The message names the PE read of g_next at src/yuan/vectors.py:10 (src/common/vectors.py:3) against the Pool DMA write at src/gptneo/load.py:25, which raises own to 48 in that increment; the read had waited for own >= 0. The change moved g_next from the small batch to two of the six own_columns DMAs of 16 each, and cut SMALL to 1. vectors.py:5 still waited for small at 16 * SMALL, now b_up alone. The PE wait for own at 16 * OWN, 96, is in src/gptneo/finish.py:7, and src/schedule.py runs vectors.emit before finish.emit. The cure is to let vectors.emit wait for own at 16 * OWN, the count that includes both halves of g_next.

~~~diff
--- a/src/yuan/vectors.py
+++ b/src/yuan/vectors.py
@@ -1,8 +1,8 @@
 from src.common import vectors
-from src.gptneo.load import SMALL
+from src.gptneo.load import OWN
 def emit(k):
     at, sem = k.at, k.sem
-    k.pe.wait_ge(sem["small"], 16 * SMALL)
+    k.pe.wait_ge(sem["own"], 16 * OWN)
     k.pe.wait_ge(sem["cos"], 48)
     k.pe.wait_ge(sem["down_act"], 2)
     vectors.spread(k, k.psum["turns"][0][:, 0:192], at["turns"][:, :])
~~~

The g_next message should be gone, since PE then waits for all six own loads. The check likely still fails afterwards with a data race in bank 4: merge.emit's first PE write against the ACT copy of z, because no PE wait on z_act stands between them.

~~~text
tile_stack_gptneo_yuan_nllbd.py: 47 modules, 1214 lines
E   concourse.bass_interp.WorkerRaceCondition: Worker process crashed during simulation: 1 (exit code 1), 4 (exit code 1)
E   Worker 1 raised bass_rust.PsumBankConflict: PSUM bank conflict (core 0): Activation READ(bank4) and the earlier PE WRITE(bank4) both use PSUM bank 4, partitions 0-31, and nothing orders them: the earlier instruction is PE instruction #1149 and engine Activation is only synchronized with PE instructions through #1148. Two engines may not access one 2048-byte PSUM bank within the same 32-partition quadrant at the same time, reads included and whether or not their bytes overlap (here partitions 0-127 on PE and 0-127 on Activation): the bank is one single-ported RAM per partition and the hardware does not arbitrate. On trn2 the NEFF runs to completion and NRT reports TRAINIUM_NC_ERROR_TYPE_PSUM_COLLISION (NRT_EXEC_COMPLETED_WITH_ERR, code 1004), a colliding read can return corrupted data and a colliding Activation or DVE write is mostly dropped; measured for every pairing of a PE write, an Activation read or write and a DVE read or write in one block, clean across quadrants and across banks. Order the two with a semaphore wait, or put them on different banks. (neuron-cc's scheduler f
E   Prior Instruction I-2098 :  PE Matmult out=[dt.float32@bank4_set:[[512, 128], [1, 128]]] in=[dt.bfloat16@timed_kernel/cols3_207_set:[[128, 3], [1, 128]], dt.bfloat16@timed_kernel/pick_123_set:[[1024, 3], [1, 128]]] start_tensor_calc=True stop_tensor_calc=False tile_size=(32, 128) tile_position=(0, 0)  layer=timed_kernel
E   Current Instruction I-2097 : ACT Activation wait:S[z_pe]>=1 out=[dt.bfloat16@timed_kernel/z_161_set:[[128, 128], [1, 128]]] in=[dt.float32@bank4_set:[[512, 128], [1, 128]], 0, 1, 0] func=ActivationFunctionType.Copy  update:S[z_act]++1 layer=timed_kernel
E   Prior WRITE AP: PhysicalAccessPattern(ap=[[512, 128], [1, 128]], offset=0, dtype=dt.float32, dynamic_ap_info=None, memref='bank4', memsetref='bank4_set', shape_register=None, bass_ap=None)
E   Current READ AP: PhysicalAccessPattern(ap=[[512, 128], [1, 128]], offset=0, dtype=dt.float32, dynamic_ap_info=None, memref='bank4', memsetref='bank4_set', shape_register=None, bass_ap=None)
E   Prior Instruction Traceback:
E     File "test_sim_stack_gptneo_yuan_nllbd.py", line 1161, in test_tile_stack_gptneo_yuan_nllbd
E       _rtest()
E     File "test_sim_stack_gptneo_yuan_nllbd.py", line 867, in test_tile_stack_gptneo_yuan_nllbd
E       _ret = tile_stack_gptneo_yuan_nllbd_kernel(tc, ins, outs)
E     File "src/main.py:13, in tile_stack_gptneo_yuan_nllbd_kernel
E       schedule__run(k)
E     File "src/schedule.py:120, in schedule__run
E       schedule__attention(k)
E     File "src/schedule.py:73, in schedule__attention
E       nllbd_merge__emit(k, 0, at["mixes3"], "got_mix3")
E     File "src/nllbd/merge.py:10, in nllbd_merge__emit
E       common_pe__chain(k, acc, pairs, stop=False)
E     File "src/common/pe.py:3, in common_pe__chain
E       mm = k.pe.matmul(out, lhst, rhs, start=start and n == 0, stop=stop and n == len(pairs) - 1, **how)
E   Current Instruction Traceback:
E     File "test_sim_stack_gptneo_yuan_nllbd.py", line 1161, in test_tile_stack_gptneo_yuan_nllbd
E       _rtest()
E     File "test_sim_stack_gptneo_yuan_nllbd.py", line 867, in test_tile_stack_gptneo_yuan_nllbd
E       _ret = tile_stack_gptneo_yuan_nllbd_kernel(tc, ins, outs)
E     File "src/main.py:13, in tile_stack_gptneo_yuan_nllbd_kernel
E       schedule__run(k)
E     File "src/schedule.py:120, in schedule__run
E       schedule__attention(k)
E     File "src/schedule.py:72, in schedule__attention
E       yuan_output__rest(k)
E     File "src/yuan/output.py:24, in yuan_output__rest
E       common_evac__copy(k, k.act, at["z"][:, :], acc).then_inc(sem["z_act"], 1)
E     File "src/common/evac.py:3, in common_evac__copy
E       return engine.activation(out, tile, common_names__ACT.Copy) if engine is k.act else engine.tensor_copy(out, tile)
E   (The other workers' errors are in this exception's `raised`, and on stderr.)
1 failed
~~~

The g_next message is gone; bank 4 now fires, PE instruction #1149, merge's bias, against ACT's z copy. Bank 3 may serve z instead, since scores_own held it earlier. Does src/nllbd/attend.py have every bank 3 reader finish before PE goes past it?

~~~text
$ cat -n src/nllbd/attend.py | sed -n '1,60p'
1	from src.common import evac, exchange, pe, softmax
2	def emit(k, u, qt, kt, values, bias, mixt, mixes, arrived):
3	    at, sem, keys = k.at, k.sem, kt.shape[1]
4	    d, a, p0, d0, a0 = sem["at_dve"], sem["at_act"], 6 * u, 8 * u, 3 * u
5	    banks = k.psum["scores_mem" if u else "scores_own"]
6	    for h in range(2):
7	        rows, out = slice(64 * h, 64 * h + 64), banks[h][:, 0:keys]
8	        mm = pe.chain(k, out, [(qt[rows, :], kt[rows, :])], stop=u == 1, tile_position=(64 * h, 0))
9	        if u == 0:
10	            mm = pe.chain(k, out, [(at["ident"][:, :], at["causal"][:, :])], start=False)
11	        mm.then_inc(sem["at_pe"], 1)
12	    pe.warm(k, 3 + u)
13	    for h in range(2):
14	        shift, tot, scores = at["shift3"][:, h : h + 1], at["tot3"][:, h : h + 1], banks[h][:, 0:keys]
15	        k.dve.wait_ge(sem["at_pe"], p0 + h + 1)
16	        softmax.shift(k, shift, scores, d)
17	        k.act.wait_ge(d, d0 + h + 1)
18	        softmax.exp(k, at["p3"][:, h, 0:keys], scores, shift, tot, a)
19	    for h in range(2):
20	        tot = at["tot3"][:, h : h + 1]
21	        k.dve.wait_ge(a, a0 + h + 1)
22	        softmax.inverse(k, tot, d)
23	        k.dve.wait_ge(d, d0 + 2 * h + 3)
24	        softmax.diagonal(k, at["inv3"][:, h, :], at["ident"][:, :], tot, d)
25	        k.pe.wait_ge(d, d0 + 2 * h + 4)
26	        for j in range(keys // 128):
27	            tile = k.psum["weights"][h][:, j * 128 : j * 128 + 128]
28	            mm = k.pe.matmul(tile, at["p3"][:, h, j * 128 : j * 128 + 128], at["inv3"][:, h, :])
29	        mm.then_inc(sem["at_pe"], 1)
30	    k.act.wait_ge(sem["at_pe"], p0 + 3)
31	    evac.copy(k, k.act, at["pt3"][:, 0, 0:keys], k.psum["weights"][0][:, 0:keys]).then_inc(a, 1)
32	    k.dve.wait_ge(sem["at_pe"], p0 + 4)
33	    evac.copy(k, k.dve, at["pt3"][:, 1, 0:keys], k.psum["weights"][1][:, 0:keys]).then_inc(d, 1)
34	    for h in range(2):
35	        if h == 0:
36	            k.pe.wait_ge(a, a0 + 3)
37	        else:
38	            k.pe.wait_ge(d, d0 + 7)
39	        pairs = [(v[:, 64 * h : 64 * h + 64], at["pt3"][:, h, j * 128 : j * 128 + 128]) for j, v in enumerate(values)]
40	        pe.chain(k, k.psum["mix3"][0][64 * h : 64 * h + 64, 0:128], pairs, tile_position=(0, 64 * h)).then_inc(sem["at_pe"], 1)
41	    k.dve.wait_ge(sem["at_pe"], p0 + 6)
42	    evac.plus(k, k.dve, mixt, k.psum["mix3"][0][:, 0:128], bias).then_inc(d, 1)
43	    k.pool.wait_ge(d, d0 + 8)
44	    exchange.gather_rows(k, mixes, mixt, arrived)
~~~

Yes for the bank 3 scores: in src/nllbd/attend.py DVE waits for the first ACT exp (lines 21-24) and PE waits for that DVE work (line 25) before it goes on to z. Does the check pass with z moved from bank 4 to bank 3?

The message names a PSUM bank 4 conflict: ACT's z copy at src/yuan/output.py:24, which waits for z_pe, against PE instruction #1149, merge's bias at src/nllbd/merge.py:10; ACT is ordered only after PE through #1148. The change gave z bank 4 and runs output.rest right before merge.emit, whose bank is also 4; PE has no wait on z_act between them. In bank 3 the earlier scores are read by DVE and ACT before PE passes src/nllbd/attend.py:25. The next plan entry there is scores_mem: PE first waits for got_x2, whose gather follows ACT's merge copy, and that copy stands behind the z copy on ACT. So PE need not stop for z_act.

~~~diff
--- a/src/common/banks.py
+++ b/src/common/banks.py
@@ -18,7 +18,7 @@
     "proj": (0, 1, 2),
     "scores_own": (3, 0),
     "weights": (6, 7),
-    "z": (4,),
+    "z": (3,),
     "mix3": (1,),
     "mem": (6, 7),
     "merge": (4,),
~~~

The bank 4 conflict should be gone and no conflict is expected in bank 3, since both neighbours of z there are ordered through attend.emit and through got_x2. The check likely passes; the remaining risk is the later all_z gather and its output DMA.

~~~text
tile_stack_gptneo_yuan_nllbd.py: 47 modules, 1214 lines
Relative error of output 0 in the simulator: 2.730e-03
Relative error of output 1 in the simulator: 4.044e-03
Relative error of output 2 in the simulator: 6.658e-03
1 passed
~~~

The fix was run again with one part left out at a time (lines of the changed kernel):
- src/common/banks.py:21: needed; without it: E   concourse.bass_interp.WorkerRaceCondition: Worker process crashed during simulation: 1 (exit code 1), 2 (exit code 1), 3 (exit code 1), 4 (exit code 1), 7 (exit code 1)
- src/yuan/vectors.py:2: needed; without it: E   NameError: name 'OWN' is not defined
- src/yuan/vectors.py:5: needed; without it: E   NameError: name 'SMALL' is not defined

## Why

The change moved g_next's load from the small batch to two of the six Pool DMAs that raise own, but src/yuan/vectors.py:5 still waited for small. PE's read at line 10 had no wait on own ahead of it, and the first run stopped with RaceCondition on g_next. With the wait on own at 16 * OWN as the only new patch, that message went, and the run stopped with PsumBankConflict in bank 4 between PE's merge bias and ACT's z copy. With z moved to bank 3 the check passed; without that move a WorkerRaceCondition came back. In these runs PE's g_next read failed behind waits on semaphores that its load did not raise, and held behind the full count of the one it raised: small before the change, own in the version that passed.

Read before the verdict: src/common/arena.py:1-80, src/schedule.py:1-80, src/yuan/vectors.py:1-40, src/common/banks.py:1-40, src/nllbd/merge.py:1-30, lib/concourse/race_detector.pyi:112-172.
